# Will this change to a Trainium2 kernel pass its check?

The kernel runs 3 model parts in a row (whispe, codegen350, persimmon) on the 8 cores of one Trainium2 chip. It is written with Tile and Bass and kept as a source tree under src/, which a build step joins into one file. The check builds it, runs it in the instruction-level simulator with the race detector on, and compares the outputs with a reference. The source before the change passes.

## The change

~~~diff
--- a/src/codegen350/flow.py
+++ b/src/codegen350/flow.py
@@ -7,12 +7,10 @@
 from src.common.planner import SP, Op
 from src.persimmon import enter as enter3
 from src.persimmon.merge import Merge
-from src.whispe import finish as finish1
 WEIGHTS = 22.0
 def run(kit):
     kit.arena.stage("codegen350.run")
-    outs = finish1.buffers(kit) + buffers(kit) + enter3.buffers(kit)
-    with Channel(kit, outs, 4) as channel:
+    with Channel(kit, buffers(kit) + enter3.buffers(kit), 3) as channel:
         planner.emit(ops(kit, channel), {**attend.SHAPE.pools()})
 def ops(kit, channel):
     live = kit.live
@@ -21,9 +19,7 @@
     last, values = qkv.Turned(kit, attend.SHAPE, qkv.Q, (LAST,)), qkv.Values(kit, attend.SHAPE, qkv.V, (0, 1))
     out = keys.ops(0) + first.ops(1) + values.ops(4) + last.ops(6)
     def behind():
-        kit.stream.pump(4, gate=live.gate2)
-        finish1.send(kit, channel, live.gate2)
-        finish1.store(kit)
+        kit.stream.pump(8, gate=live.gate2)
     out.append(Op(SP, 0.0, behind, out[:1]))
     one, zero = attend.block(kit, FIRST), attend.block(kit, LAST)
     out += one.ops(2, [values.last], keys.puts + first.puts)
@@ -35,7 +31,7 @@
     out += ups[1].ops(20, 0.25, ups[0], ())
     enter = enter3.Enter(kit, channel)
     out += enter.ops(12, downs[0].sent)
-    out += downs[1].ops(22, 0.25, ups[1].gelus + [zero.last, enter.sent])
+    out += downs[1].ops(22, 0.25, ups[1].gelus + [zero.last])
     out += Merge(kit).ops(18, WEIGHTS, [enter.sent])
     return out
 
--- a/src/persimmon/flow.py
+++ b/src/persimmon/flow.py
@@ -4,25 +4,27 @@
 from src.common.exchange import Channel
 from src.persimmon import down, finish, up
 from src.persimmon.config import HT, IN
+from src.whispe import finish as finish1
 def run(kit):
     kit.arena.stage("persimmon.up")
     chunks = IN // COLS
-    outs = finish2.buffers(kit) + finish.buffers(kit)
-    with Channel(kit, outs, chunks + 3) as channel:
+    outs = finish1.buffers(kit) + finish2.buffers(kit) + finish.buffers(kit)
+    with Channel(kit, outs, chunks + 4) as channel:
         for m in range(HT):
             up.run(kit, m)
             if m == 0:
-                kit.stream.pump(chunks, gate=kit.live.gate3)
+                finish1.send(kit, channel, kit.live.gate3)
+                finish1.store(kit)
         finish2.run(kit, LAST)
         for n in range(2):
             finish2.keep(kit, LAST, n)
         finish2.send(kit, channel)
+        finish2.store(kit)
         kit.arena.stage("persimmon.down")
         for n in range(chunks):
             down.run(kit, n, channel)
             if n >= 2:
                 finish.run(kit, n - 2)
-        finish2.store(kit)
         finish.run(kit, chunks - 2)
         finish.store(kit, 0, chunks - 1, channel)
         finish.run(kit, chunks - 1)
--- a/src/schedule.py
+++ b/src/schedule.py
@@ -15,8 +15,8 @@
     *vecs.bufs("vecs1", FIRST, plan.FFN),
     *vecs.bufs("vecs2", FIRST, LAST),
     Buf("warm.act", (P, 1), F32, FIRST, LAST),
-    Buf("y0", (config.ROWS + 1, WIDTH), BF16, FIRST, plan2.RUN),
-    Buf("y0all", (config.ROWS, CORES, WIDTH), BF16, plan2.RUN, plan2.RUN),
+    Buf("y0", (config.ROWS + 1, WIDTH), BF16, FIRST, LAST),
+    Buf("y0all", (config.ROWS, CORES, WIDTH), BF16, plan3.UP, LAST),
     Buf("y1", (config2.ROWS + 1, config3.IN), BF16, FIRST, LAST),
     Buf("y1all", (config2.ROWS, CORES, WIDTH), BF16, plan3.UP, LAST),
 ]
--- a/src/whispe/begin.py
+++ b/src/whispe/begin.py
@@ -3,7 +3,7 @@
 from src.common.planner import PE, Op
 from src.whispe import norm_a, out_proj, qkv
 from src.whispe.config import BLOCKS
-AHEAD = 9
+AHEAD = 11
 def loads(kit, first, rest):
     nc = kit.nc
     norm_a.load(kit)
~~~

## Review

The change moves the finish1 exchange from codegen350 to persimmon, drops one dependency, changes pump counts and the lifetime of y0 and y0all. What does the whole of src/persimmon/flow.py look like before the change, and in what order do its sends, stores and pumps stand?

~~~text
$ cat -n src/persimmon/flow.py | sed -n '1,50p'
1	from src.codegen350 import finish as finish2
2	from src.codegen350.flow_dims import LAST
3	from src.common.dims import COLS
4	from src.common.exchange import Channel
5	from src.persimmon import down, finish, up
6	from src.persimmon.config import HT, IN
7	def run(kit):
8	    kit.arena.stage("persimmon.up")
9	    chunks = IN // COLS
10	    outs = finish2.buffers(kit) + finish.buffers(kit)
11	    with Channel(kit, outs, chunks + 3) as channel:
12	        for m in range(HT):
13	            up.run(kit, m)
14	            if m == 0:
15	                kit.stream.pump(chunks, gate=kit.live.gate3)
16	        finish2.run(kit, LAST)
17	        for n in range(2):
18	            finish2.keep(kit, LAST, n)
19	        finish2.send(kit, channel)
20	        kit.arena.stage("persimmon.down")
21	        for n in range(chunks):
22	            down.run(kit, n, channel)
23	            if n >= 2:
24	                finish.run(kit, n - 2)
25	        finish2.store(kit)
26	        finish.run(kit, chunks - 2)
27	        finish.store(kit, 0, chunks - 1, channel)
28	        finish.run(kit, chunks - 1)
29	        finish.store(kit, chunks - 1, chunks, channel)
~~~

The change edits the buffer table so that y0 lives until LAST and y0all from plan3.UP to LAST. What stages and buffers does the whole of src/schedule.py list, and how are they handed to the arena?

~~~text
$ cat -n src/schedule.py | sed -n '1,60p'
1	from contextlib import ExitStack
2	from concourse import mybir
3	from src.codegen350 import config as config2, flow as flow2, plan as plan2
4	from src.common import consts, stream, vecs
5	from src.common.arena import Buf
6	from src.common.dims import BF16, CORES, F32, P, WIDTH
7	from src.common.kit import Kit
8	from src.persimmon import config as config3, flow as flow3, plan as plan3
9	from src.whispe import begin, config, flow, plan
10	ENGINES = {mybir.EngineType.SP, mybir.EngineType.PE, mybir.EngineType.Activation, mybir.EngineType.DVE, mybir.EngineType.Pool}
11	STAGES = plan.STAGES + plan2.STAGES + plan3.STAGES
12	FIRST, LAST = STAGES[0], STAGES[-1]
13	SHARED = [
14	    *consts.bufs(FIRST, LAST),
15	    *vecs.bufs("vecs1", FIRST, plan.FFN),
16	    *vecs.bufs("vecs2", FIRST, LAST),
17	    Buf("warm.act", (P, 1), F32, FIRST, LAST),
18	    Buf("y0", (config.ROWS + 1, WIDTH), BF16, FIRST, plan2.RUN),
19	    Buf("y0all", (config.ROWS, CORES, WIDTH), BF16, plan2.RUN, plan2.RUN),
20	    Buf("y1", (config2.ROWS + 1, config3.IN), BF16, FIRST, LAST),
21	    Buf("y1all", (config2.ROWS, CORES, WIDTH), BF16, plan3.UP, LAST),
22	]
23	def run(tc, ins, outs):
24	    with ExitStack() as stack:
25	        loads = config.loads(ins) + config2.loads(ins) + config3.loads(ins)
26	        bufs = SHARED + stream.bufs(loads, FIRST) + plan.BUFS + plan2.BUFS + plan3.BUFS
27	        kit = Kit(tc, ins, outs, bufs, STAGES, loads)
28	        kit.arena.open(stack)
29	        with tc.manual_schedule(engines=ENGINES):
30	            everything(kit)
31	def everything(kit):
32	    groups = [vecs.Vecs(kit, "vecs1", config.COLUMNS), vecs.Vecs(kit, "vecs2", config2.COLUMNS + config3.COLUMNS)]
33	    kit.vecs = vecs.Groups(groups)
34	    kit.consts = consts.Consts(kit)
35	    begin.loads(kit, *groups)
36	    begin.run(kit, groups[0])
37	    kit.consts.cast_rest(kit)
38	    groups[1].turn(0)
39	    flow.attention(kit)
40	    flow.mlp(kit)
41	    flow2.run(kit)
42	    flow3.run(kit)
~~~

src/schedule.py imports stream from src.common and builds its ring buffers from the loads. How does the stream place its loads, and what does pump count and gate?

~~~text
$ cat -n src/common/stream.py | sed -n '1,46p'
1	from dataclasses import dataclass
2	from src.common.arena import Buf
3	from src.common.dims import BF16, P
4	from src.common.order import wait_for
5	SLOT = 4096
6	SLOTS = 16
7	SEMS = 12
8	TICKS = 16
9	@dataclass
10	class Load:
11	    name: str
12	    last: str
13	    views: list
14	def bufs(loads, first):
15	    return [Buf(f"ring{s}", (P, SLOT), BF16, first, loads[s::SLOTS][-1].last) for s in range(SLOTS)]
16	class Stream:
17	    def __init__(self, kit, loads):
18	        self.kit, self.slots, self.loads, self.next, self.ring = kit, {}, loads, 0, 0
19	        self.sems = [kit.tc.alloc_semaphore(f"stream{i}") for i in range(SEMS)]
20	    def fetch(self, tile, pairs, queue, gate=None):
21	        sem = self.sems[self.ring % SEMS]
22	        self.ring += 1
23	        with self.kit.tc.tile_critical(name="fetch", done={(sem, TICKS * len(pairs)): [tile[:]]}) as section:
24	            for out, view in pairs:
25	                queue.dma_start(out=out, in_=view).then_inc(sem, TICKS)
26	        if gate is not None:
27	            wait_for(self.kit, section, gate, "the exchange has the DMA engines")
28	    def pump(self, count, gate=None):
29	        for load in self.loads[self.next : self.next + count]:
30	            slot, at, pairs = self.kit.arena.take(f"ring{self.next % SLOTS}"), 0, []
31	            for view in load.views:
32	                n = 1
33	                for x in view.shape[1:]:
34	                    n *= x
35	                dst = slot[:, at : at + n]
36	                if len(view.shape) == 3:
37	                    dst = dst.rearrange("p (a b) -> p a b", a=view.shape[1])
38	                pairs.append((dst, view))
39	                at += n
40	            assert at <= SLOT, load.name
41	            self.fetch(slot, pairs, self.kit.nc.sync, gate)
42	            gate = None
43	            self.slots[load.name] = slot
44	            self.next += 1
45	    def get(self, name):
46	        return self.slots[name]
~~~

src/common/exchange.py defines the Channel both flows use. What does the third argument of Channel count?

~~~text
$ cat -n src/common/exchange.py | sed -n '1,28p'
1	from src.common.dims import GROUPS
2	from src.common.order import wait_for
3	class Channel:
4	    def __init__(self, kit, outs, sems, stream=None):
5	        self.kit = kit
6	        self.guard = kit.tc.collective(replica_groups=GROUPS, shared_outs=outs, sems=sems, stream=stream)
7	    def __enter__(self):
8	        self.cc = self.guard.__enter__()
9	        self.free = list(self.cc.sems)
10	        return self
11	    def __exit__(self, *args):
12	        return self.guard.__exit__(*args)
13	    def _send(self, dst, src, gate=None, **how):
14	        sem = self.free.pop(0)
15	        inc = self.cc.remote_dma_broadcast_einops(dst, src, remote_sem=sem, **how)
16	        if gate is not None:
17	            wait_for(self.kit, self.cc.last_trigger, gate, "the DMA engines are another exchange's")
18	        return self.cc.wait_inc(sem, inc, acquire=[dst])
19	    def gather(self, dst, src, pattern, gate=None):
20	        return self._send(dst, src, gate, repeat=pattern)
21	    def swap(self, dst, src, pattern):
22	        return self._send(dst, src, rearrange=pattern)
23	def gather(kit, dst, src, pattern, stream=None):
24	    with Channel(kit, [dst], 1, stream) as ch:
25	        return ch.gather(dst, src, pattern)
26	def swap(kit, dst, src, pattern, stream=None):
27	    with Channel(kit, [dst], 1, stream) as ch:
28	        return ch.swap(dst, src, pattern)
~~~

In src/whispe/begin.py AHEAD rises from 9 to 11. Where is AHEAD used?

~~~text
$ cat -n src/whispe/begin.py | sed -n '1,28p'
1	from src.codegen350 import angles
2	from src.common import planner, softmax
3	from src.common.planner import PE, Op
4	from src.whispe import norm_a, out_proj, qkv
5	from src.whispe.config import BLOCKS
6	AHEAD = 9
7	def loads(kit, first, rest):
8	    nc = kit.nc
9	    norm_a.load(kit)
10	    first.load(nc.scalar)
11	    kit.stream.pump(1)
12	    b_v = kit.live.b_v = kit.sb("whispe.b_v")
13	    kit.stream.fetch(b_v, [(b_v[:], kit.ins["whispe_b_v"][:].partition_broadcast(128))], nc.sync)
14	    kit.stream.pump(2)
15	    kit.consts.load_rest(kit)
16	    rest.load(nc.sync)
17	    angles.load(kit, nc.sync)
18	    kit.stream.pump(2)
19	    out_proj.load(kit)
20	    kit.stream.pump(AHEAD - 4)
21	def run(kit, first):
22	    softmax.prepare(kit, "whispe", kit.nc.vector.memset, kit.nc.gpsimd.memset)
23	    ops = [Op(PE, 0.4, lambda: first.turn(0), ready=5.5, rank=1.5)]
24	    for j in range(BLOCKS):
25	        block = norm_a.Block(kit, j)
26	        ops += block.ops(ops[:1])
27	        ops += qkv.ops(kit, j, block.puts)
28	    planner.emit(ops, {"proj": len(qkv.BANKS)})
~~~

The begin loads pump AHEAD plus one loads in four calls, and src/schedule.py runs the attention and mlp of src/whispe/flow.py after them. In what order do the pumps of that file stand against the readers of the ring?

~~~text
$ cat -n src/whispe/flow.py | sed -n '1,30p'
1	from src.codegen350 import angles
2	from src.codegen350 import enter as enter2
3	from src.common import softmax, warm
4	from src.common.dims import ACTF
5	from src.common.exchange import Channel
6	from src.whispe import attend, ffn, out_proj
7	WAIT = 10
8	HANDOVER = 20
9	def attention(kit):
10	    kit.arena.stage("whispe.attend")
11	    with Channel(kit, attend.buffers(kit), len(attend.parts())) as channel:
12	        attend.run(kit, channel)
13	    kit.arena.stage("whispe.out")
14	    warm.table(kit, ACTF.Gelu_apprx_tanh)
15	    angles.run(kit, (4, 5))
16	    out_proj.residual(kit)
17	    warm.matmuls(kit, 7, WAIT)
18	    out_proj.run(kit)
19	    kit.stream.pump(9, gate=kit.live.gate1)
20	    out_proj.keep(kit)
21	def mlp(kit):
22	    kit.arena.stage("whispe.ffn")
23	    softmax.prepare(kit, "codegen350", kit.nc.gpsimd.memset)
24	    with Channel(kit, enter2.buffers(kit), 1) as channel:
25	        ffn.run(kit)
26	        kit.stream.pump(3)
27	        kit.arena.stage("codegen350.enter")
28	        enter2.run(kit, channel)
29	    warm.table(kit, ACTF.Exp)
30	    warm.matmuls(kit, 7, HANDOVER)
~~~

The stream assigns load i to ring i modulo 16 with a lifetime ending at the last load of that ring. Which loads does whispe declare, in what order, and with what last stages?

~~~text
$ cat -n src/whispe/config.py | sed -n '1,23p'
1	from src.common.dims import AXES, BLOCK, KT, OWN, P
2	from src.common.stream import Load
3	TOKENS = 768
4	BLOCKS = TOKENS // BLOCK
5	ROWS = BLOCKS * OWN
6	TILES = TOKENS // P
7	HIDDEN = 4096
8	CHUNK = 512
9	CHUNKS = HIDDEN // CHUNK
10	SCALE = 0.125
11	SPEC = {f"whispe_w_{x}": (None, AXES) for x in "qkv"} | {f"whispe_b_{x}": (AXES,) for x in "qkv"}
12	COLUMNS = [f"whispe_{x}" for x in ("g_a", "b_a", "b_q", "b_k", "g_m", "b_m", "b_up")]
13	def loads(ins):
14	    k_tiles = lambda name: ins["whispe_" + name].rearrange("(k p) c -> p k c", p=P)
15	    out = [Load("whispe.qkv", "whispe.begin", [k_tiles("w_q"), k_tiles("w_k"), k_tiles("w_v")])]
16	    w_o = k_tiles("w_o")
17	    out += [Load(f"whispe.o{h}", "whispe.out", [w_o[:, h * KT // 2 : (h + 1) * KT // 2, :]]) for h in range(2)]
18	    up, down = k_tiles("w_up"), k_tiles("w_down")
19	    per = CHUNK // P
20	    for c in range(CHUNKS):
21	        out.append(Load(f"whispe.up{c}", "whispe.ffn", [up[:, :, c * CHUNK : (c + 1) * CHUNK]]))
22	        out.append(Load(f"whispe.down{c}", "whispe.ffn", [down[:, c * per : (c + 1) * per, :]]))
23	    return out
~~~

Lines read give loads 0 to 18 to whispe; with AHEAD at 11 the nine loads of flow line 19 become 12 to 20, so ring3 and ring4, holding up0 and down0, are retaken before ffn.run reads them. What do the docs say of a tile used after its bytes were taken by a newer tile?

~~~text
$ grep -rnE '(released|stale|overlap|offset=|evict|overwritten|still in use|alive|liveness|last use)' docs
(library or docs, not printed)
~~~

The ring arithmetic makes src/whispe/ffn.py decisive. In what order do the chunks run, and do reads of up0 and down0 come after the pump of flow line 19 has taken rings 3 and 4 again?

~~~text
$ cat -n src/whispe/ffn.py | sed -n '1,37p'
1	from src.common.dims import ACTF, COLS, KT, P, WIDTH
2	from src.whispe.config import CHUNK, CHUNKS, ROWS
3	UP, DOWN = (3, 4, 5), (6, 7)
4	PER = CHUNK // P
5	def up(kit, c):
6	    nc, live = kit.nc, kit.live
7	    w = kit.stream.get(f"whispe.up{c}").rearrange("p (k c) -> p k c", c=CHUNK)
8	    ps, hid = kit.ps("whispe.up", UP, (P, PER, ROWS)), kit.sb("whispe.hid")
9	    for m in range(PER):
10	        for k in range(KT):
11	            nc.tensor.matmul(ps[:, m, :], lhsT=w[:, k, m * P : (m + 1) * P], rhs=live.h2[:, k, :], start=k == 0, stop=k == KT - 1)
12	    for m in range(PER):
13	        nc.scalar.activation(hid[:, m, :], ps[:, m, :], ACTF.Gelu_apprx_tanh, bias=kit.vecs.col("whispe_b_up", c * PER + m))
14	    return hid
15	def down(kit, c, hid):
16	    nc, live = kit.nc, kit.live
17	    w = kit.stream.get(f"whispe.down{c}").rearrange("p (k c) -> p k c", c=WIDTH)
18	    for n, ps in enumerate(live.down):
19	        for m in range(PER):
20	            last = c == CHUNKS - 1 and m == PER - 1
21	            rhs = w[:, m, n * COLS : (n + 1) * COLS]
22	            nc.tensor.matmul(ps[:], lhsT=hid[:, m, :], rhs=rhs, start=False, stop=last, skip_group_check=True)
23	def residual(kit):
24	    nc, live = kit.nc, kit.live
25	    live.down = [kit.ps("whispe.down", [b], (ROWS, COLS)) for b in DOWN]
26	    for n, ps in enumerate(live.down):
27	        cols = slice(n * COLS, (n + 1) * COLS)
28	        nc.tensor.matmul(ps[:], lhsT=kit.consts.pick3[: ROWS + 1, :], rhs=live.hi[: ROWS + 1, cols], start=True, stop=False, skip_group_check=True)
29	        nc.tensor.matmul(ps[:], lhsT=kit.consts.eye[:ROWS, :ROWS], rhs=live.lo[:, cols], start=False, stop=False, skip_group_check=True)
30	def run(kit):
31	    before = up(kit, 0)
32	    residual(kit)
33	    for c in range(1, CHUNKS):
34	        hid = up(kit, c)
35	        down(kit, c - 1, before)
36	        before = hid
37	    down(kit, CHUNKS - 1, before)
~~~

ffn.run reads up0 first and down0 at chunk 1, both after flow line 19 has pumped. The change also drops enter.sent from the dependencies of downs[1] and moves the y0 gather behind gate3. Which lines in src/codegen350 and elsewhere set gate2 and gate3, and which send through the shared channel?

~~~text
$ grep -rnE 'gate[23]|\.gather\(|\.swap\(|\.sent\b|def (send|store|keep)' src
src/common/exchange.py:25:        return ch.gather(dst, src, pattern)
src/common/exchange.py:28:        return ch.swap(dst, src, pattern)
src/whispe/finish.py:10:def send(kit, channel, gate):
src/whispe/finish.py:11:    channel.gather(kit.live.y0all[:], kit.live.y0[:ROWS, :], "R p c -> S p R c", gate)
src/whispe/finish.py:12:def store(kit):
src/whispe/out_proj.py:42:def keep(kit):
src/whispe/attend.py:18:            channel.swap(kit.live.mixed[:, :, a:b], kit.live.mix[:, :, a:b], "R p S c -> S p R c")
src/persimmon/down.py:16:    return channel.swap(live.got3[n][:], part[:], "R (S p) t c -> S (R p) t c")
src/persimmon/flow.py:15:                kit.stream.pump(chunks, gate=kit.live.gate3)
src/persimmon/enter.py:25:    def send(self):
src/persimmon/enter.py:26:        self.channel.gather(self.kit.live.ng[:], self.own[:], "R p k c -> S p R k c")
src/persimmon/enter.py:39:        self.sent = Op(NET, net(0.5), self.send, [put], rank)
src/persimmon/enter.py:41:        return [total, stats, root, *centers, flip, put, self.sent, *keeps, Op(POOL, 1.1, self.double, keeps, rank + 5)]
src/persimmon/up.py:11:            live.gate3 = mm
src/persimmon/finish.py:20:def store(kit, a, b, channel):
src/persimmon/finish.py:23:    channel.gather(live.y2all[rows], live.y2[rows, :], "R p c -> S p R c")
src/codegen350/down.py:24:    def send(self):
src/codegen350/down.py:25:        self.channel.swap(self.kit.live.got[self.j][:], self.part[:], "R (S p) t c -> S (R p) t c")
src/codegen350/down.py:33:        self.sent = Op(NET, net(1.0), self.send, list(puts), rank)
src/codegen350/down.py:34:        return out + puts + [self.sent]
src/codegen350/flow.py:24:        kit.stream.pump(4, gate=live.gate2)
src/codegen350/flow.py:25:        finish1.send(kit, channel, live.gate2)
src/codegen350/flow.py:37:    out += enter.ops(12, downs[0].sent)
src/codegen350/flow.py:38:    out += downs[1].ops(22, 0.25, ups[1].gelus + [zero.last, enter.sent])
src/codegen350/flow.py:39:    out += Merge(kit).ops(18, WEIGHTS, [enter.sent])
src/codegen350/enter.py:21:    channel.gather(live.hg[:], own[:], "R p k c -> S p R k c")
src/codegen350/finish.py:17:def keep(kit, j, n):
src/codegen350/finish.py:23:def send(kit, channel):
src/codegen350/finish.py:24:    channel.gather(kit.live.y1all[:], kit.live.y1[:ROWS, :WIDTH], "R p c -> S p R c")
src/codegen350/finish.py:25:def store(kit):
src/codegen350/qkv.py:19:                    self.kit.live.gate2 = mm
~~~

gate2 is set in src/codegen350/qkv.py line 19 and gate3 in src/persimmon/up.py line 11. For the ring hazard, the docs list pointed to docs/trainium-docs/programming-models/02-tile.md lines 29 to 48. What does its section on offsets say of a first write on the bytes of an earlier tile?

~~~text
$ cat -n docs/trainium-docs/programming-models/02-tile.md | sed -n '44,67p'
(library or docs, not printed)
~~~

For tiles placed with offset=, the docs state that a first write waits for the last use of tiles written earlier on its bytes. Still open are later writers of y0, since its gather moves from RUN to UP, and the count of part. Which lines of the whole of src/ name y0, codegen350.part, codegen350.got, y2all, live.sum or gate3?

~~~text
$ grep -rnE '\by0\b|y2all|"codegen350\.(part|got|hid|mix|sum|y)|live\.sum|gate3|self\.scores|self\.keys|return \{' src
src/main.py:6:    return {**config1.SPEC, **config2.SPEC, **config3.SPEC}
src/schedule.py:18:    Buf("y0", (config.ROWS + 1, WIDTH), BF16, FIRST, plan2.RUN),
src/common/heads.py:25:        return {"scores": len(self.scores), "keys": len(self.keys), "row": 1, "mixed": 1}
src/common/heads.py:90:        keys = [Op(PE, pe(BLOCK, BLOCK), lambda p=p: self.keys(p), [copy], rank, pool="keys") for p in range(self.pairs)]
src/whispe/finish.py:5:    nc.scalar.copy(live.y0[:ROWS, :COLS], live.down[0][:])
src/whispe/finish.py:6:    nc.vector.tensor_copy(live.y0[:ROWS, COLS:], live.down[1][:])
src/whispe/finish.py:11:    channel.gather(kit.live.y0all[:], kit.live.y0[:ROWS, :], "R p c -> S p R c", gate)
src/whispe/out_proj.py:10:    live.y0, live.y1 = kit.sb("y0"), kit.sb("y1")
src/whispe/out_proj.py:17:    kit.stream.fetch(live.y0, [(live.y0[ROWS : ROWS + 1, :], row("codegen350_b_down"))], nc.sync)
src/persimmon/flow.py:15:                kit.stream.pump(chunks, gate=kit.live.gate3)
src/persimmon/plan.py:21:    Buf("y2all", (P, CORES, COLS), BF16, UP, DOWN),
src/persimmon/enter.py:17:        return self.kit.live.sum[i][LO:HI, :]
src/persimmon/up.py:11:            live.gate3 = mm
src/persimmon/finish.py:6:    live.y2, live.y2all = kit.sb("y2"), kit.sb("y2all")
src/persimmon/finish.py:8:    return [t[:] for t in (*live.got3, live.y2all)]
src/persimmon/finish.py:12:        live.sum3 = kit.ps("persimmon.sum", [BANK], (P, COLS))
src/persimmon/finish.py:14:    ps = live.sum3[rows, :]
src/persimmon/finish.py:23:    channel.gather(live.y2all[rows], live.y2[rows, :], "R p c -> S p R c")
src/persimmon/finish.py:26:        (nc.sync if n % 2 else nc.scalar).dma_start(out=out, in_=live.y2all[n * OWN : (n + 1) * OWN])
src/codegen350/down.py:6:    kit.live.got = [kit.sb("codegen350.got") for _ in range(BLOCKS)]
src/codegen350/down.py:11:        self.part = kit.sb("codegen350.part")
src/codegen350/flow.py:19:    live.hid, live.mix = kit.sb("codegen350.hid"), kit.sb("codegen350.mix")
src/codegen350/plan.py:28:    Buf("codegen350.mix", (P, BLOCKS, BLOCK), BF16, RUN, RUN),
src/codegen350/plan.py:29:    Buf("codegen350.hid", (P, HT, BLOCKS, BLOCK), BF16, RUN, RUN),
src/codegen350/plan.py:30:    Buf("codegen350.part", (P, 2, WIDTH), BF16, RUN, RUN, 2),
src/codegen350/plan.py:31:    Buf("codegen350.got", (P, 2, WIDTH), BF16, RUN, RUN, 2),
src/codegen350/finish.py:8:    live.sum = []
src/codegen350/finish.py:11:        ps = kit.ps("codegen350.sum", [BANKS[n]], (ROWS, COLS))
src/codegen350/finish.py:12:        nc.tensor.matmul(ps[rows, :], lhsT=kit.consts.pick3[: Y0 + 1, rows], rhs=live.y0[: Y0 + 1, cols], start=True, stop=False)
src/codegen350/finish.py:16:        live.sum.append(ps)
src/codegen350/finish.py:19:    (kit.nc.vector.tensor_copy if n else kit.nc.scalar.copy)(kit.live.y1[rows, cols], kit.live.sum[n][rows, :])
~~~

The src/ grep showed y0 written at whispe/finish.py lines 5 and 6 and out_proj.py line 17 alone, and part and got with count 2. The docs state that a first write waits for the last use, but the lines read leave open whether uses written later, such as those of up0 after the pump of flow line 19, count.

## Verdict

1. The change moves the y0 gather and store from codegen350.run to persimmon.up, moves finish2.store, drops enter.sent before downs[1], raises AHEAD to 11 and loads the rest in RUN.
2. Loads: begin now pumps 12 and whispe/flow.py line 19 pumps 9. Before, line 19 ended at load 18; now it ends at load 20 and retakes ring3 and ring4 before ffn.py reads up0 and down0. This risk weighs most. 02-tile.md line 48 makes the first write wait for the old tile's last use; SP likely stalls until PE has read them. Loads 12 to 18 stand ahead on SP, so no cycle appears in the lines read. Whether later-written uses count stays open.
3. y0: its copies in whispe/finish.py lines 5 and 6 precede the gather, and no later writer exists in src/. Its life now runs to LAST.
4. Semaphores: Channel pops one per send. RUN sends two swaps and one gather, 3. UP sends y0, y1, one swap for each chunk and two gathers, chunks + 4.
5. With enter.sent dropped before downs[1], part and got have count 2. The banks of codegen350.sum were not read and stay open.
6. Space: the full plan was not summed and stays open.

Forecast: passes.

## The check

~~~text
tile_stack_whispe_codegen350_persimmon.py: 45 modules, 1471 lines
Relative error of output 0 in the simulator: 3.338e-03
Relative error of output 1 in the simulator: 4.806e-03
Relative error of output 2 in the simulator: 5.597e-03
1 passed
~~~

## What the pass rests on

The check passed, so up0 and down0 survive although flow.py line 19 retakes ring3 and ring4 in the text before ffn.run reads them. Whether this rests on a new tile for each load is still unseen. Does one tile per ring, kept for all its loads, let loads 19 and 20 replace up0 and down0 before they are read?

Line 30 of src/common/stream.py takes a new tile for each load, so up0 keeps a tile of its own and the first write of load 19 waits for that tile's last use, written later in ffn.run. With one tile kept per ring, that wait goes: load 19 is then an ordinary second write to the tile, and the matmuls of up0 and down0, written after it, should read codegen350.qkvo and codegen350.up instead. AHEAD at 11 creates this case, since at 9 the pump ends at load 18.

~~~diff
--- a/src/common/stream.py
+++ b/src/common/stream.py
@@ -27,7 +27,10 @@
             wait_for(self.kit, section, gate, "the exchange has the DMA engines")
     def pump(self, count, gate=None):
         for load in self.loads[self.next : self.next + count]:
-            slot, at, pairs = self.kit.arena.take(f"ring{self.next % SLOTS}"), 0, []
+            ring = f"ring{self.next % SLOTS}"
+            if ring not in self.slots:
+                self.slots[ring] = self.kit.arena.take(ring)
+            slot, at, pairs = self.slots[ring], 0, []
             for view in load.views:
                 n = 1
                 for x in view.shape[1:]:
~~~

Wrong values: the build and the simulator likely finish without a race or a deadlock, and output 0 should fail the comparison, since chunk 0 of the whispe feed-forward likely multiplies by weights of codegen350.

~~~text
tile_stack_whispe_codegen350_persimmon.py: 45 modules, 1474 lines
Relative error of output 0 in the simulator: 5.856e-01
Relative error of output 1 in the simulator: 5.824e-01
Relative error of output 2 in the simulator: 5.700e-01
E   AssertionError: relative error 5.855548e-01 > 2e-2 in output 0
E   assert 0.5855548438653374 < 0.02
1 failed
~~~

## Why

With AHEAD at 11, src/whispe/flow.py line 19 pumps up to load 20, so in the text ring3 and ring4 are taken again before src/whispe/ffn.py reads up0 and down0. src/common/stream.py line 30 takes a new tile for each load, and that version passed. For tiles placed with offset=, 02-tile.md line 48 has a tile's first write wait for the last use of tiles written earlier on its bytes. With one tile kept per ring, output 0 failed at 5.856e-01, likely because the matmuls of up0 and down0 read loads 19 and 20. The try changed all rings, so it does not isolate these two.

In these runs, the outputs matched where each load took its own tile, and failed where a ring's loads shared one while AHEAD stood at 11.

Read before the verdict: src/persimmon/flow.py:1-50, src/schedule.py:1-60, src/common/stream.py:1-46, src/common/exchange.py:1-28, src/whispe/begin.py:1-28, src/whispe/flow.py:1-30, src/whispe/config.py:1-23, src/whispe/ffn.py:1-37, docs/trainium-docs/programming-models/02-tile.md:44-67.
